# Will this change to a Trainium2 kernel pass its check?

The kernel runs 3 model parts in a row (starcoder3, gmlpb, pe) on the 8 cores of one Trainium2 chip. It is written with Tile and Bass and kept as a source tree under src/, which a build step joins into one file. The check builds it, runs it in the instruction-level simulator with the race detector on, and compares the outputs with a reference. The source before the change passes.

## The change

~~~diff
--- a/src/star/attend.py
+++ b/src/star/attend.py
@@ -1,7 +1,7 @@
 from src.common import softmax
 from src.common.clock import Ring
 from src.common.plan import region
-from src.star.config import TILES, EARLY
+from src.star.config import TILES
 UNITS = [(t, h) for t in range(TILES) for h in range(3)]
 def place(s):
     f = region(s, "F")
@@ -19,7 +19,7 @@
     r0, nb = span(t)
     n, pe = nb * 128, s.pe
     b, ps = ring.take(pe)
-    need = [s.m["qk", p, j] for p in range(1 if t < EARLY else 2) for j in (None, h)]
+    need = [s.m["qk", p, j] for p in range(1 if t < 3 else 2) for j in (None, h)]
     pe.wait(*need, s.m["diag"], s.m["edge"], s.m["ident"])
     pe.e.matmul(ps[:, :n], lhsT=s.q[:, h, t * 128 : (t + 1) * 128], rhs=s.k[:, r0 * 128 : r0 * 128 + n], start=True, stop=False)
     if t >= 3:
@@ -36,7 +36,7 @@
     s.m["p", u] = softmax.finish(s, s.m["started", u], s.soft)
 def turn(s, u, ring):
     t, h = UNITS[u]
-    clock = s.dve if u % 2 and t < EARLY else s.act
+    clock = s.act
     if h == 0:
         s.pT_now, s.m["pT"] = s.pT.open(), []
     i, pT, credit = s.pT_now
--- a/src/star/config.py
+++ b/src/star/config.py
@@ -2,7 +2,7 @@
 T, D = 640, 3072
 TILES = 5
 SCALE = 0.088388348
-PASSES = ((0, 256), (256, 384))
-EARLY = 2
+A, B = (0, 384), (384, 256)
+PASSES = (A, B)
 CHUNKS = ((0, 2), (2, 3))
 
--- a/src/star/first.py
+++ b/src/star/first.py
@@ -2,14 +2,14 @@
 from src.common.clock import Ring
 from src.common.kit import BF, F32, ALU, ACT
 from src.common.plan import region
-from src.star.config import N, TILES, D, EARLY
+from src.star.config import N, TILES, D
 def place(s):
     f, b, d = region(s, "F"), region(s, "B"), region(s, "D")
     s.x = Ring([f.take(f"xin{i}", [128, D]) for i in range(4)])
     s.wq = b.take("wq", [128, 24, 384])
     s.wk, s.wv = s.early.take("wk", [128, 24, 32]), s.early.take("wv", [128, 24, 32])
-    s.hT = (d.take("hTa", [128, 24, 256]), d.take("hTb", [128, 24, 384]))
-    s.ln_junk = region(s, "D", 24576).take("ln_junk", [128, D])
+    s.hT = (d.take("hTa", [128, 24, 384]), d.take("hTb", [128, 24, 256]))
+    s.ln_junk = region(s, "D", 18432).take("ln_junk", [128, D])
     s.gab = s.early.take("gab", [128, 2, 24], F32)
     s.ln_small = s.early.take("ln_small", [128, TILES, 44], F32)
 def load_first(s):
@@ -75,10 +75,10 @@
         s.m["turned", t].append((ring, b, ps, s.pe.mark(last)))
     s.x.give(i, s.m["turned", t][-1][3])
 def copy(s, t, clocks):
-    p, c = (0, t) if t < EARLY else (1, t - EARLY)
+    p, c = (0, t) if t < 3 else (1, t - 3)
     for piece, (ring, b, ps, done) in enumerate(s.m["turned", t]):
         clock = clocks[piece]
-        clock.wait(done, s.m["ln_sums"] if p else None)
+        clock.wait(done, s.m["ln_sums"])
         out = s.hT[p][:, piece * 8 : piece * 8 + 8, c * 128 : (c + 1) * 128]
         src = half(ps).rearrange("p (k t) -> p k t", k=8)
         s.m["raw", p, piece, c] = clock.mark(clock.e.copy(out, src) if clock is s.act else clock.e.tensor_copy(out, src))
@@ -87,11 +87,11 @@
     s.dve.wait(s.m["tables_raw"])
     for i, t in enumerate((s.ga, s.ba)):
         s.m["gab"] = s.dve.mark(s.dve.e.tensor_copy(s.gab[:, i], t))
-def gain(s, p, turns):
+def gain(s, p, helper):
     s.m["h", p] = []
     for k in range(24):
-        e = turns[k % len(turns)]
-        e.wait(s.m["gab"], *(s.m["raw", p, k // 8, c] for c in range((EARLY, TILES - EARLY)[p])))
+        e = helper if k % 4 == 3 else s.pool
+        e.wait(s.m["gab"], *(s.m["raw", p, k // 8, c] for c in range((3, 2)[p])))
         h, g, b = s.hT[p][:, k], s.gab[:, 0, k : k + 1], s.gab[:, 1, k : k + 1]
         ins = e.e.activation(h, h, ACT.Identity, bias=b, scale=g) if e is s.act else e.e.tensor_scalar(h, h, g, b, ALU.mult, ALU.add)
         s.m["h", p].append(e.mark(ins))
--- a/src/star/order.py
+++ b/src/star/order.py
@@ -19,43 +19,44 @@
     first.sum_on_act(s, 2)
     first.normalise(s, 0)
     first.stats(s, 1)
+    first.squares_on_act(s, 2)
     wide, A, D = B(4, 5, 6, 7, 0, 1, 2, 3), s.act, s.dve
     first.turn(s, 0, wide)
-    first.copy(s, 0, (A, A, A))
     first.load_rest(s)
-    first.widen_gain(s)
     first.normalise(s, 1)
     first.turn(s, 1, wide)
-    first.copy(s, 1, (D, D, D))
-    first.squares_on_act(s, 2)
-    qkv.own_weights(s)
-    first.gain(s, 0, (s.pool, s.pool, s.pool, A))
-    accs = [B(j).take(s.pe) for j in range(4)]
+    first.copy(s, 0, (D, D, D))
     first.stats_from_sums(s, 2)
     first.normalise(s, 2)
-    first.stats(s, 3)
+    first.turn(s, 2, wide)
+    first.copy(s, 1, (A, A, A))
+    first.copy(s, 2, (A, D, A))
+    qkv.own_weights(s)
+    first.widen_gain(s)
+    first.gain(s, 0, s.act)
+    accs = [B(j).take(s.pe) for j in range(4)]
     for k in range(24):
         qkv.chunk(s, 0, k, accs)
-        if k == 2:
-            s.m["tables"] = rope.tables(s, s.raw_tables, s.m["tables_raw"], 5, 64, True, s.wide, s.turn_ring, (s.cos, s.sin))
-        if k == 6:
-            first.turn(s, 2, s.turn_ring)
-            first.copy(s, 2, (A, A, A))
+        if k == 0:
+            first.stats(s, 3)
+        if k == 4:
             first.normalise(s, 3)
-            first.stats(s, 4)
-            first.normalise(s, 4)
-        if k == 14:
             first.turn(s, 3, s.turn_ring)
             first.copy(s, 3, (A, A, A))
-    first.turn(s, 4, s.turn_ring)
-    first.copy(s, 4, (A, D, A))
-    vectors.turn(s, s.turn_ring)
-    s.m["rows_gone"] = [(s.dve, s.dve.n), (s.pe, s.pe.n)]
-    qkv.send_kv(s, 0, *accs[3], B(3))
+            first.stats(s, 4)
+        if k == 12:
+            first.normalise(s, 4)
+            first.turn(s, 4, s.turn_ring)
+            first.copy(s, 4, (A, A, A))
+            vectors.turn(s, s.turn_ring)
+            qkv.scale_bias(s)
+        if k == 16:
+            s.m["tables"] = rope.tables(s, s.raw_tables, s.m["tables_raw"], 5, 64, True, s.wide, s.turn_ring, (s.cos, s.sin))
     out.load(s, s.pid["sp"])
     up.load(s)
-    first.gain(s, 1, (D, s.pool, A, D, s.pool, D, A, D))
-    qkv.scale_bias(s)
+    s.m["rows_gone"] = [(s.dve, s.dve.n), (s.pe, s.pe.n)]
+    first.gain(s, 1, s.dve)
+    qkv.send_kv(s, 0, *accs[3], B(3))
     s.preload(ACT.Exp)
     for j in range(3):
         qkv.evacuate(s, 0, j, *accs[j], B(j))
@@ -63,17 +64,22 @@
     accs = B(0, 1)
     s.score_ring, s.flip_ring, s.mix_ring = B(2, 3, 4), B(5, 6), B(7)
     qkv.send_kv(s, 1, *next(qkv.block(s, 1, None, accs)), accs)
+    for part in qkv.block(s, 1, 0, accs):
+        pass
+    qkv.evacuate(s, 1, 0, *part, accs)
+    qkv.rotate(s, 1, 0, s.flip_ring)
+    qkv.receive_kv(s, 0)
+    qkv.rotate(s, 0, None, s.flip_ring)
+    qkv.turn_v(s, (0, 1, 2), s.flip_ring)
     units = _units(s)
-    for j in range(3):
-        for third, part in enumerate(qkv.block(s, 1, j, accs)):
-            if third == 0 and j < 2:
-                qkv.receive_kv(s, j)
-                qkv.rotate(s, j, None, s.flip_ring)
-                qkv.turn_v(s, ((0, 1), (2, 3, 4))[j], s.flip_ring)
-            if (j, third) != (0, 0):
-                next(units)
+    for j in (1, 2):
+        for part in qkv.block(s, 1, j, accs):
+            next(units)
         qkv.evacuate(s, 1, j, *part, accs)
         qkv.rotate(s, 1, j, s.flip_ring)
+    qkv.receive_kv(s, 1)
+    qkv.rotate(s, 1, None, s.flip_ring)
+    qkv.turn_v(s, (3, 4), s.flip_ring)
     s.attention = units
 def _small_loads(s):
     raw = Count(s.tc, "tables_raw")
@@ -97,6 +103,8 @@
 def back(s):
     B = s.banks.ring
     wo = B(0, 1)
+    for _ in range(5):
+        next(s.attention)
     for t in range(5):
         for third, _ in enumerate(out.tile(s, t, wo)):
             next(s.attention, None)
@@ -109,11 +117,11 @@
     s.m["mixall_read"] = [(s.pe, s.pe.n)]
     attention_over = [(s.pe, s.pe.n), (s.dve, s.dve.n), (s.act, s.act.n), (s.pool, s.pool.n), *s.m["mix_read"]]
     ring = B(2, 3, 4)
+    up.block(s, 0, 0, ring)
     norm2.turn(s, 2, s.flip_ring)
-    up.block(s, 0, 0, ring)
-    norm2.turn(s, 3, s.flip_ring)
     norm2.normalise(s, 4)
     up.block(s, 0, 1, ring)
+    norm2.turn(s, 3, s.flip_ring)
     up.block(s, 0, 2, ring)
     norm2.turn(s, 4, s.flip_ring)
     down.send_residual(s)
--- a/src/star/qkv.py
+++ b/src/star/qkv.py
@@ -4,7 +4,7 @@
 from src.common.kit import F32, ALU, ACT
 from src.common.plan import region
 from src.common.vectors import col
-from src.star.config import N, SCALE, T, PASSES, EARLY
+from src.star.config import N, SCALE, T, PASSES
 def place(s):
     g = s.g
     s.q, s.k, s.vT, s.v = (g.take(n, sh) for n, sh in (("q", [128, 3, T]), ("k", [128, T]), ("vT", [128, T]), ("v", [128, 5, 128])))
@@ -87,7 +87,7 @@
     s.dve.wait(s.m["vec"])
     s.m["vec"] = s.dve.mark(s.dve.e.tensor_scalar(s.bq_scaled, s.vec_cols[:, s.vec_at[N + "b_q"] :][:, :3], SCALE, None, ALU.mult))
 def turn_v(s, tiles, ring):
-    p = 0 if tiles[0] < EARLY else 1
+    p = 0 if tiles[0] < 3 else 1
     i, ps = ring.take(s.pe)
     s.pe.wait(s.m["vT", p])
     for c, t in enumerate(tiles):
~~~

## Review

The diff moves ln_junk from offset 24576 to 18432 of region D, reorders first.py's turns and makes the copies wait on ln_sums for every tile. From src/star/first.py around those hunks: what waits guard ln_junk, xin and the sums, and which engine does each step?

~~~text
$ cat -n src/star/first.py | sed -n '1,80p'
1	from src.common.banks import half
2	from src.common.clock import Ring
3	from src.common.kit import BF, F32, ALU, ACT
4	from src.common.plan import region
5	from src.star.config import N, TILES, D, EARLY
6	def place(s):
7	    f, b, d = region(s, "F"), region(s, "B"), region(s, "D")
8	    s.x = Ring([f.take(f"xin{i}", [128, D]) for i in range(4)])
9	    s.wq = b.take("wq", [128, 24, 384])
10	    s.wk, s.wv = s.early.take("wk", [128, 24, 32]), s.early.take("wv", [128, 24, 32])
11	    s.hT = (d.take("hTa", [128, 24, 256]), d.take("hTb", [128, 24, 384]))
12	    s.ln_junk = region(s, "D", 24576).take("ln_junk", [128, D])
13	    s.gab = s.early.take("gab", [128, 2, 24], F32)
14	    s.ln_small = s.early.take("ln_small", [128, TILES, 44], F32)
15	def load_first(s):
16	    s.m["x"], s.m["wq"] = {}, []
17	    for t in range(3):
18	        _load_x(s, t)
19	    by_partition = lambda n: s.ins[N + n].rearrange("(p k) n -> p k n", p=128)
20	    s.m["wkv"] = [s.stream.load(t, by_partition(n)) for t, n in ((s.wk, "w_k"), (s.wv, "w_v"))]
21	    _load_wq(s, 0)
22	def load_rest(s):
23	    _load_x(s, 3)
24	    _load_wq(s, 1)
25	    _load_x(s, 4)
26	    _load_wq(s, 2)
27	    _load_wq(s, 3)
28	def _load_wq(s, g):
29	    k = slice(6 * g, 6 * g + 6)
30	    s.m["wq"] += [s.stream.load(s.wq[:, k], s.ins[N + "w_q"].rearrange("(p k) n -> p k n", p=128)[:, k])] * 6
31	def _load_x(s, t):
32	    i, slot, free = s.x.open()
33	    cuts = (0, D // 2, D) if t == 0 else (0, D)
34	    src = s.ins[N + "x"][t * 128 : (t + 1) * 128, :]
35	    s.m["x"][t] = (i, slot, [s.stream.load(slot[:, a:b], src[:, a:b], free) for a, b in zip(cuts, cuts[1:])])
36	def stats(s, t):
37	    dve, act, (_, x, loaded), sm = s.dve, s.act, s.m["x"][t], s.ln_small[:, t]
38	    for k in range(6):
39	        dve.wait(loaded[-1] if k > 2 else loaded[0])
40	        last = dve.e.bn_stats(sm[:, 6 * k : 6 * k + 6], x[:, k * 512 : (k + 1) * 512])
41	    dve.wait(dve.mark(last))
42	    mv = dve.mark(dve.e.bn_aggr(sm[:, 36:38], sm[:, 0:36].rearrange("p (a b) -> p a b", b=6)))
43	    act.wait(mv, s.m["eps"])
44	    s.m["ln_sd", t] = act.mark(act.e.activation(sm[:, 38:39], sm[:, 37:38], ACT.Sqrt, bias=s.eps, scale=1.0))
45	def sum_on_act(s, t):
46	    act, (_, x, loaded), sm = s.act, s.m["x"][t], s.ln_small[:, t]
47	    act.wait(*loaded)
48	    s.m["ln_sum"] = act.mark(act.e.activation(s.ln_junk, x, ACT.Copy, accum_out=sm[:, 40:41]))
49	def squares_on_act(s, t):
50	    act, (_, x, _), sm = s.act, s.m["x"][t], s.ln_small[:, t]
51	    act.wait(s.m["ln_sum"])
52	    s.m["ln_sums"] = act.mark(act.e.activation(s.ln_junk, x, ACT.Square, accum_out=sm[:, 41:42]))
53	def stats_from_sums(s, t):
54	    dve, act, sm = s.dve, s.act, s.ln_small[:, t]
55	    dve.wait(s.m["ln_sums"])
56	    dve.wait(dve.mark(dve.e.tensor_scalar(sm[:, 36:38], sm[:, 40:42], 1.0 / D, None, ALU.mult)))
57	    minus_var = dve.mark(dve.e.scalar_tensor_tensor(sm[:, 42:43], sm[:, 36:37], sm[:, 36:37], sm[:, 37:38], ALU.mult, ALU.subtract))
58	    act.wait(minus_var)
59	    s.m["ln_sd", t] = act.mark(act.e.activation(sm[:, 38:39], sm[:, 42:43], ACT.Sqrt, bias=s.eps, scale=-1.0))
60	def normalise(s, t):
61	    dve, (i, x, _), sm = s.dve, s.m["x"][t], s.ln_small[:, t]
62	    dve.wait(s.m["ln_sd", t])
63	    dve.wait(dve.mark(dve.e.reciprocal(sm[:, 39:40], sm[:, 38:39])))
64	    for piece in range(3):
65	        c = x[:, piece * 1024 : (piece + 1) * 1024]
66	        s.m["xn", t] = dve.mark(dve.e.tensor_scalar(c, c, sm[:, 36:37], sm[:, 39:40], ALU.subtract, ALU.mult))
67	def turn(s, t, ring):
68	    i, x, _ = s.m["x"][t]
69	    x, s.m["turned", t] = x.rearrange("p (q k) -> p k q", k=24), []
70	    for piece in range(3):
71	        b, ps = ring.take(s.pe)
72	        s.pe.wait(s.m["xn", t], s.m["ident"])
73	        for k in range(8):
74	            last = s.pe.e.transpose(half(ps)[:, k * 128 : (k + 1) * 128], x[:, piece * 8 + k], s.c["ident"])
75	        s.m["turned", t].append((ring, b, ps, s.pe.mark(last)))
76	    s.x.give(i, s.m["turned", t][-1][3])
77	def copy(s, t, clocks):
78	    p, c = (0, t) if t < EARLY else (1, t - EARLY)
79	    for piece, (ring, b, ps, done) in enumerate(s.m["turned", t]):
80	        clock = clocks[piece]
~~~

Every ln_junk writer is on Act, and the DVE's stats_from_sums waits on ln_sums; hT sizes imply byte offsets whose units are still unseen. From the order.py hunks: what surrounds the reordered steps, and which rings and marks does the front use?

~~~text
$ cat -n src/star/order.py | sed -n '1,80p'
1	from src.common import consts, fold, rope, vectors
2	from src.common.clock import Count
3	from src.common.kit import ACT
4	from src.gmlp import plan as gplan
5	from src.pe import plan as eplan
6	from src.star import attend, down, first, norm2, out, qkv, up
7	from src.star.config import N
8	def front(s):
9	    B = s.banks.ring
10	    s.m["eps"] = s.dve.mark(s.dve.e.memset(s.eps, 1e-5))
11	    first.load_first(s)
12	    _small_loads(s)
13	    s.preload(ACT.Sqrt)
14	    vectors.load(s)
15	    consts.build(s)
16	    fold.build(s)
17	    s.turn_ring = B(5, 6, 7)
18	    first.stats(s, 0)
19	    first.sum_on_act(s, 2)
20	    first.normalise(s, 0)
21	    first.stats(s, 1)
22	    wide, A, D = B(4, 5, 6, 7, 0, 1, 2, 3), s.act, s.dve
23	    first.turn(s, 0, wide)
24	    first.copy(s, 0, (A, A, A))
25	    first.load_rest(s)
26	    first.widen_gain(s)
27	    first.normalise(s, 1)
28	    first.turn(s, 1, wide)
29	    first.copy(s, 1, (D, D, D))
30	    first.squares_on_act(s, 2)
31	    qkv.own_weights(s)
32	    first.gain(s, 0, (s.pool, s.pool, s.pool, A))
33	    accs = [B(j).take(s.pe) for j in range(4)]
34	    first.stats_from_sums(s, 2)
35	    first.normalise(s, 2)
36	    first.stats(s, 3)
37	    for k in range(24):
38	        qkv.chunk(s, 0, k, accs)
39	        if k == 2:
40	            s.m["tables"] = rope.tables(s, s.raw_tables, s.m["tables_raw"], 5, 64, True, s.wide, s.turn_ring, (s.cos, s.sin))
41	        if k == 6:
42	            first.turn(s, 2, s.turn_ring)
43	            first.copy(s, 2, (A, A, A))
44	            first.normalise(s, 3)
45	            first.stats(s, 4)
46	            first.normalise(s, 4)
47	        if k == 14:
48	            first.turn(s, 3, s.turn_ring)
49	            first.copy(s, 3, (A, A, A))
50	    first.turn(s, 4, s.turn_ring)
51	    first.copy(s, 4, (A, D, A))
52	    vectors.turn(s, s.turn_ring)
53	    s.m["rows_gone"] = [(s.dve, s.dve.n), (s.pe, s.pe.n)]
54	    qkv.send_kv(s, 0, *accs[3], B(3))
55	    out.load(s, s.pid["sp"])
56	    up.load(s)
57	    first.gain(s, 1, (D, s.pool, A, D, s.pool, D, A, D))
58	    qkv.scale_bias(s)
59	    s.preload(ACT.Exp)
60	    for j in range(3):
61	        qkv.evacuate(s, 0, j, *accs[j], B(j))
62	        qkv.rotate(s, 0, j, s.turn_ring)
63	    accs = B(0, 1)
64	    s.score_ring, s.flip_ring, s.mix_ring = B(2, 3, 4), B(5, 6), B(7)
65	    qkv.send_kv(s, 1, *next(qkv.block(s, 1, None, accs)), accs)
66	    units = _units(s)
67	    for j in range(3):
68	        for third, part in enumerate(qkv.block(s, 1, j, accs)):
69	            if third == 0 and j < 2:
70	                qkv.receive_kv(s, j)
71	                qkv.rotate(s, j, None, s.flip_ring)
72	                qkv.turn_v(s, ((0, 1), (2, 3, 4))[j], s.flip_ring)
73	            if (j, third) != (0, 0):
74	                next(units)
75	        qkv.evacuate(s, 1, j, *part, accs)
76	        qkv.rotate(s, 1, j, s.flip_ring)
77	    s.attention = units
78	def _small_loads(s):
79	    raw = Count(s.tc, "tables_raw")
80	    for t, n in ((s.ga, "g_a"), (s.ba, "b_a")):
~~~

order.py lines 8 to 77 showed the front. The order.py hunk changes which V tiles are turned together, and the qkv.py hunk the tile bound by which turn_v picks its pass: how do chunk, send_kv, receive_kv, block and evacuate place their data, which pass widths do they assume, and what do they wait on?

~~~text
$ cat -n src/star/qkv.py | sed -n '1,80p'
1	from src.common import rope
2	from src.common.banks import half
3	from src.common.clock import Ring
4	from src.common.kit import F32, ALU, ACT
5	from src.common.plan import region
6	from src.common.vectors import col
7	from src.star.config import N, SCALE, T, PASSES, EARLY
8	def place(s):
9	    g = s.g
10	    s.q, s.k, s.vT, s.v = (g.take(n, sh) for n, sh in (("q", [128, 3, T]), ("k", [128, T]), ("vT", [128, T]), ("v", [128, 5, 128])))
11	    at = g.at_ - g.first
12	    s.rope_s = Ring([g.take(f"rope_s{i}", [128, 384]) for i in range(4)])
13	    s.rope_a, s.rope_b = (Ring([g.take(f"rope_{n}{i}", [128, 384]) for i in range(2)]) for n in "ab")
14	    s.x2s = region(s, "G", at).take("x2s", [80, 8, 384])
15	    c = region(s, "B", 18432)
16	    s.wkv_own = c.take("wkv_own", [128, 24, 64])
17	    s.kv_own = [c.take(f"kv_own{p}", [128, n // 2]) for p, (_, n) in enumerate(PASSES)]
18	    s.kv_all = [c.take(f"kv_all{p}", [128, 2, 2, n // 2]) for p, (_, n) in enumerate(PASSES)]
19	def own_weights(s):
20	    s.dve.wait(*s.m["wkv"])
21	    for i, w in enumerate((s.wk, s.wv)):
22	        s.m["wkv_own"] = s.dve.mark(s.dve.e.tensor_copy(s.wkv_own[:, :, 32 * i : 32 * i + 32], w))
23	def _kv(s, p, k, ps):
24	    n = PASSES[p][1] // 2
25	    w = s.wkv_own[:, k]
26	    for h in range(2):
27	        last = s.pe.e.matmul(ps[64 * h : 64 * h + 64, :n], lhsT=w, rhs=s.hT[p][:, k, h * n : (h + 1) * n], start=k == 0, stop=k == 23)
28	    return last
29	def chunk(s, p, k, accs):
30	    pe = s.pe
31	    pe.wait(s.m["h", p][k], s.m["wkv_own"], s.m["wq"][k])
32	    n = PASSES[p][1]
33	    last = _kv(s, p, k, accs[3][1])
34	    if k == 23:
35	        s.m["kv", p] = pe.mark(last)
36	    for j in range(3):
37	        last = pe.e.matmul(accs[j][1][:, :n], lhsT=s.wq[:, k, j * 128 : (j + 1) * 128], rhs=s.hT[p][:, k], start=k == 0, stop=k == 23)
38	        if k == 23:
39	            s.m["acc", p, j] = pe.mark(last)
40	def block(s, p, j, ring):
41	    pe = s.pe
42	    n = PASSES[p][1]
43	    i, ps = ring.take(pe)
44	    for k in range(24):
45	        pe.wait(s.m["h", p][k])
46	        if j is None:
47	            last = _kv(s, p, k, ps)
48	        else:
49	            last = pe.e.matmul(ps[:, :n], lhsT=s.wq[:, k, j * 128 : (j + 1) * 128], rhs=s.hT[p][:, k], start=k == 0, stop=k == 23)
50	        if j is not None and k % 8 == 7 and k < 23:
51	            yield
52	    s.m[("kv", p) if j is None else ("acc", p, j)] = pe.mark(last)
53	    yield i, ps
54	def send_kv(s, p, i, ps, ring):
55	    n = PASSES[p][1] // 2
56	    s.dve.wait(s.m["kv", p])
57	    mark = s.dve.mark(s.dve.e.tensor_copy(s.kv_own[p], ps[:, :n]))
58	    ring.give(i, mark)
59	    def parts_of(rank):
60	        to = slice(32 * (rank % 4), 32 * (rank % 4) + 32)
61	        return [(s.kv_all[p][to, v, h], s.kv_own[p][64 * h + 32 * v : 64 * h + 32 * v + 32, :]) for v in range(2) for h in range(2)]
62	    s.m["kv_all", p] = s.exchange.to_group(f"kv{p}", parts_of, [mark])
63	    s.m["kv_read", p] = s.exchange.read
64	def receive_kv(s, p):
65	    act, (t0, n) = s.act, PASSES[p]
66	    act.wait(s.m["kv_all", p], s.m["vec"])
67	    whole = s.kv_all[p].rearrange("p v h t -> p v (h t)")
68	    slot, k = s.rope_s.take(act)
69	    mark = act.mark(act.e.activation(k[:, :n], whole[:, 0], ACT.Identity, bias=col(s, N + "b_k"), scale=1.0))
70	    s.m["raw_qk", p, None] = (slot, k, mark)
71	    s.m["vT", p] = act.mark(act.e.activation(s.vT[:, t0 : t0 + n], whole[:, 1], ACT.Identity, bias=col(s, N + "b_v"), scale=1.0))
72	def evacuate(s, p, j, i, ps, ring):
73	    n, act = PASSES[p][1], s.act
74	    act.wait(s.m["acc", p, j], s.m["vec"])
75	    slot, q = s.rope_s.take(act)
76	    mark = act.mark(act.e.activation(q[:, :n], ps[:, :n], ACT.Identity, bias=s.bq_scaled[:, j : j + 1], scale=SCALE))
77	    ring.give(i, mark)
78	    s.m["raw_qk", p, j] = (slot, q, mark)
79	def rotate(s, p, j, ring):
80	    slot, q, mark = s.m["raw_qk", p, j]
~~~

The qkv.py lines take widths from PASSES, and order.py interleaves units with pass-one blocks. Hazards: ln_junk or hTb bytes in region D, wide or turn_ring banks, units reaching tile 3 before pass one's K and V, tables_raw counts, row memory reuse. From attend.py in the diff: which q, K, V and p marks does each unit demand, and when?

~~~text
$ cat -n src/star/attend.py | sed -n '1,80p'
1	from src.common import softmax
2	from src.common.clock import Ring
3	from src.common.plan import region
4	from src.star.config import TILES, EARLY
5	UNITS = [(t, h) for t in range(TILES) for h in range(3)]
6	def place(s):
7	    f = region(s, "F")
8	    s.soft = softmax.rings(f, "sm", 512)
9	    s.pT = Ring([f.take(f"pT{i}", [128, 4, 3, 128]) for i in range(2)])
10	    s.mix = [f.take(f"mix{t}", [128, 3, 128]) for t in range(TILES)]
11	    e = region(s, "E")
12	    s.mixall = [e.take(f"mixall{t}", [128, 8, 3, 128]) for t in range(TILES)]
13	    s.m["mix_read"] = []
14	def span(t):
15	    first = 0 if t < 4 else 1
16	    return first, t + 1 - first
17	def scores(s, u, ring):
18	    t, h = UNITS[u]
19	    r0, nb = span(t)
20	    n, pe = nb * 128, s.pe
21	    b, ps = ring.take(pe)
22	    need = [s.m["qk", p, j] for p in range(1 if t < EARLY else 2) for j in (None, h)]
23	    pe.wait(*need, s.m["diag"], s.m["edge"], s.m["ident"])
24	    pe.e.matmul(ps[:, :n], lhsT=s.q[:, h, t * 128 : (t + 1) * 128], rhs=s.k[:, r0 * 128 : r0 * 128 + n], start=True, stop=False)
25	    if t >= 3:
26	        pe.e.matmul(ps[:, :128], lhsT=s.c["ident"], rhs=s.c["edge"], start=False, stop=False)
27	    last = pe.e.matmul(ps[:, n - 128 : n], lhsT=s.c["ident"], rhs=s.c["diag"], start=False, stop=True)
28	    s.m["s", u] = (b, ps, n, pe.mark(last))
29	def start(s, u, ring):
30	    b, ps, n, mark = s.m["s", u]
31	    if u == 0:
32	        for e in (s.dve, s.act):
33	            e.wait(s.m["rows_gone"])
34	    s.m["started", u] = softmax.start(s, b, ps, n, mark, ring, s.soft)
35	def finish(s, u):
36	    s.m["p", u] = softmax.finish(s, s.m["started", u], s.soft)
37	def turn(s, u, ring):
38	    t, h = UNITS[u]
39	    clock = s.dve if u % 2 and t < EARLY else s.act
40	    if h == 0:
41	        s.pT_now, s.m["pT"] = s.pT.open(), []
42	    i, pT, credit = s.pT_now
43	    clock.wait(*credit)
44	    nb = span(t)[1]
45	    s.m["pT"].append(softmax.turn(s, *s.m["p", u], nb, pT[:, :nb, h], ring, clock, s.soft))
46	def product(s, t, ring):
47	    r0, nb = span(t)
48	    pe = s.pe
49	    slot, pT, _ = s.pT_now
50	    b, ps = ring.take(pe)
51	    pe.wait(*s.m["pT"], *(s.m["v", r0 + k] for k in range(nb)))
52	    for k in range(nb):
53	        last = pe.e.matmul(ps[:, :384], lhsT=s.v[:, r0 + k], rhs=pT[:, k], start=k == 0, stop=k == nb - 1)
54	    done = pe.mark(last)
55	    s.pT.give(slot, done)
56	    s.dve.wait(done)
57	    mark = s.dve.mark(s.dve.e.tensor_copy(s.mix[t], ps[:, :384].rearrange("p (h t) -> p h t", h=3)))
58	    ring.give(b, mark)
59	    s.m["mix", t] = mark
60	def send(s, t):
61	    s.m["mixall", t] = s.exchange.gather(f"mix{t}", s.mixall[t], s.mix[t], "R p h t -> S p R h t", [s.m["mix", t]])
62	    s.m["mix_read"].append(s.exchange.read)
~~~

The earlier order.py lines stopped at 80. How does _units advance, and how does the out.tile loop interleave it?

~~~text
$ cat -n src/star/order.py | sed -n '78,150p'
78	def _small_loads(s):
79	    raw = Count(s.tc, "tables_raw")
80	    for t, n in ((s.ga, "g_a"), (s.ba, "b_a")):
81	        raw.add(s.act.e.dma_start(out=t, in_=s.ins[N + n].rearrange("(p k) -> p k", p=128)), 16)
82	    for t, n in zip(s.raw_tables, ("cos", "sin")):
83	        s.m["tables_raw"] = raw.add(s.act.e.dma_start(out=t, in_=s.ins[N + n].rearrange("(p t) w -> p t w", p=128)), 16)
84	def _units(s):
85	    for u in range(18):
86	        if u < 15:
87	            attend.scores(s, u, s.score_ring)
88	            attend.start(s, u, s.score_ring)
89	        if u >= 3 and u % 3 == 2:
90	            attend.product(s, (u - 5) // 3, s.mix_ring)
91	            attend.send(s, (u - 5) // 3)
92	        if 1 <= u < 16:
93	            attend.finish(s, u - 1)
94	        if 2 <= u < 17:
95	            attend.turn(s, u - 2, s.flip_ring)
96	        yield
97	def back(s):
98	    B = s.banks.ring
99	    wo = B(0, 1)
100	    for t in range(5):
101	        for third, _ in enumerate(out.tile(s, t, wo)):
102	            next(s.attention, None)
103	            if t in (2, 3) and third == 0:
104	                norm2.turn(s, t - 2, s.flip_ring)
105	        norm2.send_stats(s, t)
106	        if t:
107	            norm2.normalise(s, t - 1)
108	    s.preload(ACT.Gelu_apprx_tanh)
109	    s.m["mixall_read"] = [(s.pe, s.pe.n)]
110	    attention_over = [(s.pe, s.pe.n), (s.dve, s.dve.n), (s.act, s.act.n), (s.pool, s.pool.n), *s.m["mix_read"]]
111	    ring = B(2, 3, 4)
112	    norm2.turn(s, 2, s.flip_ring)
113	    up.block(s, 0, 0, ring)
114	    norm2.turn(s, 3, s.flip_ring)
115	    norm2.normalise(s, 4)
116	    up.block(s, 0, 1, ring)
117	    up.block(s, 0, 2, ring)
118	    norm2.turn(s, 4, s.flip_ring)
119	    down.send_residual(s)
120	    for m in range(3, 6):
121	        up.block(s, 0, m, ring)
122	    down.load(s, [s.m["h2", 4], *s.m["mixall_read"], *(s.m["acc", 1, j] for j in range(3)), s.m["vT", 1], s.m["kv_read", 1]])
123	    gplan.load_first(s, attention_over)
124	    down.add_bias(s)
125	    s.down_ring = B(5, 6, 7, 0)
126	    for m in range(6):
127	        up.block(s, 1, m, ring)
128	        if m == 4:
129	            for t in range(2):
130	                down.partial(s, 0, t, s.down_ring, (s.dve, s.act)[t % 2])
131	            down.send(s, 0, 0, 2)
132	    up_over = [(s.pe, s.pe.n), (s.act, s.act.n)]
133	    for t in (2, 3):
134	        down.partial(s, 0, t, s.down_ring, (s.dve, s.act)[t % 2])
135	    down.send(s, 0, 2, 2)
136	    gplan.load_second(s, up_over, s.m["got", 0])
137	    eplan.load_early(s, up_over)
138	    s.bulk = iter([(0, 4)] + [(j, t) for j in range(1, 6) for t in range(5)])
139	    fill(s, 1)
140	    down.send(s, 0, 4, 1)
141	    fill(s, 2)
142	    down.own(s, 0, range(4), s.down_ring, s.act)
143	def fill(s, n):
144	    for _ in range(n):
145	        j, t = next(s.bulk, (None, None))
146	        if j is None:
147	            return
148	        down.partial(s, j, t, s.down_ring, s.act)
~~~

The region sizes of D are still unseen, and ln_junk moves inside it by the first.py hunk. What unit do region offsets use, and which regions overlap which others in the plan that first.py imports?

~~~text
$ cat -n src/common/plan.py | sed -n '1,60p'
1	from src.common.arena import Region
2	from src.common.kit import KB
3	SPANS = {
4	    "G": (0, 30),
5	    "A": (30, 66),
6	    "B": (66, 102),
7	    "C": (102, 120),
8	    "D": (120, 150),
9	    "E": (150, 180),
10	    "F": (180, 206),
11	}
12	def region(s, span, first=0, last=None):
13	    a, b = SPANS[span]
14	    return Region(s.arena, a * KB + first, a * KB + last if last else b * KB)
~~~

plan.py showed D at kilobytes 120 to 150, so hTa fills 0 to 18432 and ln_junk 18432 to 24576 inside the new hTb, whose copies wait on ln_sums. From that plan: which modules place other tiles in D, E, F or the early part, and at which offsets?

~~~text
$ grep -rnE 'region\(|early|EARLY|Exchange\(|s\.wide\b|raw_tables|\.rows\b|class Exchange|def to_group|def gather' src
src/pe/plan.py:7:    f, a, c, b = region(s, "F"), region(s, "A"), region(s, "C", 6144), region(s, "B")
src/pe/plan.py:22:    s.ejunk = region(s, "F", 24 * 1024 + 1792).take("ejunk", [128, 128])
src/pe/plan.py:24:    s.elm = region(s, "E", 28672).take("elm", [48, D])
src/pe/plan.py:25:    s.ebo = region(s, "F", 24 * 1024 + 1536).take("ebo", [1, 128])
src/pe/plan.py:28:    g = region(s, "G", 2304, 4864)
src/pe/plan.py:31:    q = region(s, "G", s.xown_byte, s.xown_byte + 4096)
src/pe/plan.py:32:    r = region(s, "G", s.xown_byte + 8192, s.q_byte)
src/pe/plan.py:33:    s.ewide = [r.take("ewide0", [128, TILES, 128]), region(s, "A", 30592).take("ewide1", [128, TILES, 128])]
src/pe/plan.py:36:    s.etmp = Ring([region(s, "A", 3072 * i).take(f"etmp{i}", [128, 2, T], F32) for i in range(2)])
src/pe/plan.py:37:    s.espread = region(s, "A", 17408).take("espread", [128, 2, T], F32)
src/pe/plan.py:39:    s.ehilo, s.erows = q.take("ehilo", [128, TILES, 2, 2]), region(s, "A", 14336).take("erows", [2, 2, T])
src/pe/plan.py:41:def load_early(s, after):
src/schedule.py:30:    g = s.g = region(s, "G")
src/schedule.py:38:    early = s.early = region(s, "B", 28 * 1024)
src/schedule.py:39:    s.wide = [early.take(f"wide{i}", [128, 5, 128]) for i in range(2)]
src/schedule.py:40:    s.raw_tables = [early.take(n + "_raw", [128, 5, 64]) for n in ("cos", "sin")]
src/common/state.py:17:        self.exchange = Exchange(tc, self.pool)
src/common/plan.py:12:def region(s, span, first=0, last=None):
src/common/exchange.py:6:class Exchange:
src/common/exchange.py:31:    def gather(self, name, out, in_, pattern, after=(), **sizes):
src/common/exchange.py:38:    def to_group(self, name, parts_of, after=()):
src/gmlp/plan.py:5:    f, c, a = region(s, "F"), region(s, "C", 6144), region(s, "A")
src/gmlp/plan.py:8:    d = region(s, "D")
src/gmlp/plan.py:10:    old = region(s, "G", s.xown_byte)
src/gmlp/plan.py:19:    s.rows_a, s.rows_c = d.take("rows_a", [128, 1024]), region(s, "D", 28672).take("rows_c", [128, 1024])
src/gmlp/plan.py:20:    s.y1 = region(s, "D", 27648).take("y1", [64, 512])
src/star/down.py:8:    s.wd = region(s, "B").take("wd", [128, 6, D])
src/star/down.py:9:    e = region(s, "E")
src/star/down.py:11:    s.bd80 = region(s, "E").take("bd80", [80, D])
src/star/down.py:12:    s.part = [region(s, "E", 10240).take("part0", [128, TILES, 512]), one, e.take("part2", [128, TILES, 1536])]
src/star/down.py:13:    s.got = [region(s, "G", s.xown_byte).take("got0", [128, TILES, 512])]
src/star/down.py:14:    d = region(s, "D")
src/star/down.py:16:    s.y0 = region(s, "C").take("y0", [80, D])
src/star/first.py:5:from src.star.config import N, TILES, D, EARLY
src/star/first.py:7:    f, b, d = region(s, "F"), region(s, "B"), region(s, "D")
src/star/first.py:10:    s.wk, s.wv = s.early.take("wk", [128, 24, 32]), s.early.take("wv", [128, 24, 32])
src/star/first.py:12:    s.ln_junk = region(s, "D", 24576).take("ln_junk", [128, D])
src/star/first.py:13:    s.gab = s.early.take("gab", [128, 2, 24], F32)
src/star/first.py:14:    s.ln_small = s.early.take("ln_small", [128, TILES, 44], F32)
src/star/first.py:78:    p, c = (0, t) if t < EARLY else (1, t - EARLY)
(60 lines in all)
~~~

No tile of another module's opening steps was shown in D, but the grep was cut at 40 of 60 lines, so E, F and EARLY remain open. From that grep's exchange.py lines: can the wait for kv1, now issued after mix0's gather, be met by mix0's arrivals?

~~~text
$ cat -n src/common/exchange.py | sed -n '1,75p'
1	from concourse.replica_groups import CoreAddress, get_dma_mask_from_physical, logical_to_physical_core_id
2	from src.common.clock import Count
3	ALL = [list(range(8))]
4	LANES = 6
5	ROOT_TOTAL = 96
6	class Exchange:
7	    def __init__(self, tc, pool):
8	        self.tc, self.pool, self.n = tc, pool, 0
9	        self.lanes = [Count(tc, f"sent{i}") for i in range(LANES)]
10	        self.last = [None] * LANES
11	    def _lane(self):
12	        i = self.n % LANES
13	        self.n += 1
14	        self.pool.wait(self.last[i])
15	        return i, self.lanes[i]
16	    def _send(self, name, out, in_, after, sizes, **form):
17	        arrived = Count(self.tc, "x_" + name)
18	        barrier = {} if self.n else dict(bir_kernel_barrier=ALL)
19	        i, lane = self._lane()
20	        self.pool.wait(*after)
21	        self.pool.e.remote_dma_broadcast_einops(out, in_, arrived.sem, lane.sem, sizes=sizes or None, **form, **barrier)
22	        self.last[i] = self.read = lane.expect(self.pool.e.remote_dma_broadcast_local_sem_inc)
23	        return arrived.expect(16)
24	    def signal(self, name, after=()):
25	        arrived = Count(self.tc, "x_" + name)
26	        i, lane = self._lane()
27	        self.pool.wait(*after)
28	        ins = self.pool.e.remote_sem_update_broadcast(arrived.sem, lane.sem).ins
29	        self.last[i] = lane.expect(ins.local_sem_inc())
30	        return arrived.expect(ins.remote_sem_inc())
31	    def gather(self, name, out, in_, pattern, after=(), **sizes):
32	        return self._send(name, out, in_, after, sizes, repeat=pattern)
33	    def scatter(self, name, out, in_, pattern, after=(), **sizes):
34	        return self._send(name, out, in_, after, sizes, rearrange=pattern)
35	    def to_root(self, name, parts_of, after=()):
36	        n = len(parts_of(0))
37	        return self._direct(name, lambda rank: [(0, out, in_) for out, in_ in parts_of(rank)], 16 * n, ROOT_TOTAL * n, after, True)
38	    def to_group(self, name, parts_of, after=()):
39	        near = lambda rank: [(4 * (rank // 4) + r, out, in_) for out, in_ in parts_of(rank) for r in range(4)]
40	        n = 16 * len(near(0))
41	        return self._direct(name, near, n, n, after, False)
42	    def _direct(self, name, sends_of, most, total, after, to_root):
43	        arrived = Count(self.tc, "x_" + name)
44	        i, lane = self._lane()
45	        local, arrivals = {}, [0] * 8
46	        for arm in self.pool.e.switch_core_id():
47	            for count, n in after:
48	                self.pool.e.wait_ge(count.sem, n)
49	            rank, base = arm.logical % 8, arm.logical - arm.logical % 8
50	            engines = 0
51	            for to, out, in_ in sends_of(rank):
52	                phys = logical_to_physical_core_id(base + to, arm.node_id_4)
53	                peer, mask = CoreAddress.from_physical(phys), get_dma_mask_from_physical(arm.pa.phys, phys)
54	                self.pool.e.remote_dma(out, in_, arrived.sem, lane.sem, peer.pnc, peer.rid, mask)
55	                engines += mask.bit_count()
56	                if rank not in local:
57	                    arrivals[to] += mask.bit_count()
58	            local[rank] = engines
59	            if engines < most:
60	                self.pool.e.nop().then_inc(lane.sem, most - engines)
61	            if to_root and rank:
62	                self.pool.e.nop().then_inc(arrived.sem, total)
63	        assert all(a == total or not a for a in arrivals), arrivals
64	        self.last[i] = self.read = lane.expect(most)
65	        return arrived.expect(total)
~~~

The grep's matches past its 40 lines stay unseen. Which remaining lines of src/star place tiles in the spans E, F, A and C, and does any line outside the diff use EARLY?

~~~text
$ grep -rnE '= region\(s, "[AECF]"|EARLY|PASSES|rows_gone|\.take\("(rows|vec|up|wo|wu|wup)|def rings' src
src/pe/plan.py:7:    f, a, c, b = region(s, "F"), region(s, "A"), region(s, "C", 6144), region(s, "B")
src/pe/plan.py:22:    s.ejunk = region(s, "F", 24 * 1024 + 1792).take("ejunk", [128, 128])
src/pe/plan.py:24:    s.elm = region(s, "E", 28672).take("elm", [48, D])
src/pe/plan.py:25:    s.ebo = region(s, "F", 24 * 1024 + 1536).take("ebo", [1, 128])
src/pe/plan.py:37:    s.espread = region(s, "A", 17408).take("espread", [128, 2, T], F32)
src/common/vectors.py:10:    s.vec_rows = region.take("vec_rows", [128, 128])
src/common/vectors.py:11:    s.vec_cols = region.take("vec_cols", [128, 128], F32)
src/common/softmax.py:9:def rings(region, name, width):
src/gmlp/plan.py:5:    f, c, a = region(s, "F"), region(s, "C", 6144), region(s, "A")
src/gmlp/plan.py:7:    s.wout = [c.take("wout0", [128, 12, 512]), a.take("wout1", [128, 12, 512])]
src/gmlp/plan.py:19:    s.rows_a, s.rows_c = d.take("rows_a", [128, 1024]), region(s, "D", 28672).take("rows_c", [128, 1024])
src/star/down.py:9:    e = region(s, "E")
src/star/down.py:11:    s.bd80 = region(s, "E").take("bd80", [80, D])
src/star/down.py:16:    s.y0 = region(s, "C").take("y0", [80, D])
src/star/first.py:5:from src.star.config import N, TILES, D, EARLY
src/star/first.py:7:    f, b, d = region(s, "F"), region(s, "B"), region(s, "D")
src/star/first.py:78:    p, c = (0, t) if t < EARLY else (1, t - EARLY)
src/star/first.py:94:        e.wait(s.m["gab"], *(s.m["raw", p, k // 8, c] for c in range((EARLY, TILES - EARLY)[p])))
src/star/config.py:5:PASSES = ((0, 256), (256, 384))
src/star/config.py:6:EARLY = 2
src/star/order.py:53:    s.m["rows_gone"] = [(s.dve, s.dve.n), (s.pe, s.pe.n)]
src/star/up.py:6:    s.wu = region(s, "A").take("wu", [128, 24, 768])
src/star/attend.py:4:from src.star.config import TILES, EARLY
src/star/attend.py:7:    f = region(s, "F")
src/star/attend.py:11:    e = region(s, "E")
src/star/attend.py:22:    need = [s.m["qk", p, j] for p in range(1 if t < EARLY else 2) for j in (None, h)]
src/star/attend.py:33:            e.wait(s.m["rows_gone"])
src/star/attend.py:39:    clock = s.dve if u % 2 and t < EARLY else s.act
src/star/qkv.py:7:from src.star.config import N, SCALE, T, PASSES, EARLY
src/star/qkv.py:17:    s.kv_own = [c.take(f"kv_own{p}", [128, n // 2]) for p, (_, n) in enumerate(PASSES)]
src/star/qkv.py:18:    s.kv_all = [c.take(f"kv_all{p}", [128, 2, 2, n // 2]) for p, (_, n) in enumerate(PASSES)]
src/star/qkv.py:24:    n = PASSES[p][1] // 2
src/star/qkv.py:32:    n = PASSES[p][1]
src/star/qkv.py:42:    n = PASSES[p][1]
src/star/qkv.py:55:    n = PASSES[p][1] // 2
src/star/qkv.py:65:    act, (t0, n) = s.act, PASSES[p]
src/star/qkv.py:73:    n, act = PASSES[p][1], s.act
src/star/qkv.py:81:    t0, n = PASSES[p]
src/star/qkv.py:90:    p = 0 if tiles[0] < EARLY else 1
src/star/out.py:6:    c, g = region(s, "C"), s.g
(42 lines in all)
~~~

exchange.py lines 16 to 23 and 42 to 65 showed a Count per exchange name, so mix0 cannot meet kv1's wait. EARLY's shown users are in files the diff edits. The back hunk of order.py moves norm2's normalise of tile 4 before its turn of tile 3: which slots, waits and regions do norm2's lines show?

~~~text
$ grep -rnE . src/star/norm2.py
1:from src.common import norm
2:from src.common.banks import half
3:from src.common.clock import Ring
4:from src.common.kit import F32, ALU
5:from src.common.plan import region
6:from src.common.vectors import col
7:from src.star.config import N, TILES, D
8:def place(s):
9:    t = region(s, "G", 2304, 2304 + 2560)
10:    s.norm_st = t.take("norm_st", [128, TILES, 2], F32)
11:    s.norm_got = [t.take(f"norm_got{i}", [128, 8, 2], F32) for i in range(TILES)]
12:    s.norm_c = [t.take(f"norm_c{i}", [128, 7], F32) for i in range(TILES)]
13:    s.hn = Ring([t.take(f"hn{i}", [128, 384]) for i in range(2)])
14:    s.hown = [s.g.take(f"hown{i}", [128, 3, 128]) for i in range(TILES)]
15:    s.h2 = region(s, "D").take("h2", [128, TILES, 8, 3, 128])
16:def send_stats(s, t):
17:    s.m["stats", t] = s.exchange.gather(f"st{t}", s.norm_got[t], s.norm_st[:, t], "R p t -> S p R t", [s.m["x2", t]])
18:def normalise(s, t):
19:    dve, c = s.dve, s.norm_c[t]
20:    norm.finish1(s, s.norm_got[t], c, D, s.m["stats", t])
21:    slot, hn = s.hn.take(dve)
22:    mark = dve.mark(dve.e.tensor_scalar(hn, s.x2[:, t], c[:, 0:1], c[:, 3:4], ALU.subtract, ALU.mult))
23:    s.m["hn", t] = (slot, hn, mark)
24:def turn(s, t, ring):
25:    pe = s.pe
26:    slot, hn, mark = s.m["hn", t]
27:    b, ps = ring.take(pe)
28:    pe.wait(mark)
29:    for m in range(3):
30:        last = pe.e.transpose(half(ps)[:, m * 128 : (m + 1) * 128], hn[:, m * 128 : (m + 1) * 128], s.c["ident"])
31:    done = pe.mark(last)
32:    s.hn.give(slot, done)
33:    s.dve.wait(done)
34:    for m in range(3):
35:        mark = s.dve.mark(s.dve.e.tensor_scalar(s.hown[t][:, m], half(ps)[:, m * 128 : (m + 1) * 128], col(s, N + "g_m", m), col(s, N + "b_m", m), ALU.mult, ALU.add))
36:    ring.give(b, mark)
37:    s.m["h2", t] = s.exchange.gather(f"h{t}", s.h2[:, t], s.hown[t], "R p h t -> S p R h t", [mark])
38:    s.m["h_read"] = [*s.m.get("h_read", []), s.exchange.read]
~~~

The attend.py hunk hands every turn to Act, and attend.py lines 7 and 8 place the softmax rings in F, where first.py line 8 places xin. Which engines write and read those rings in softmax.py, how many slots are there, and what returns a slot?

~~~text
$ grep -rnE . src/common/softmax.py
1:from src.common.banks import half
2:from src.common.clock import Ring
3:from src.common.kit import BF, F32, ALU, ACT, AX
4:class Rings:
5:    def __init__(self, region, name, width):
6:        self.e = Ring([region.take(f"{name}_e{i}", [128, width]) for i in range(3)])
7:        self.p = Ring([region.take(f"{name}_p{i}", [128, width]) for i in range(3)])
8:        self.c = Ring([region.take(f"{name}_c{i}", [128, 8], F32) for i in range(4)])
9:def rings(region, name, width):
10:    return Rings(region, name, width)
11:def start(s, b, ps, n, scored, ring, r):
12:    dve, act = s.dve, s.act
13:    ci, c = r.c.take(dve)
14:    dve.wait(scored)
15:    m = dve.mark(dve.e.tensor_reduce(c[:, 0:1], ps[:, :n], AX.X, ALU.max, negate=True))
16:    ei, e = r.e.take(act)
17:    act.wait(m)
18:    ex = act.mark(act.e.activation(e[:, :n], ps[:, :n], ACT.Exp, bias=c[:, 0:1], scale=1.0, accum_out=c[:, 1:2]))
19:    ring.give(b, ex)
20:    return ci, c, ei, e, n, ex
21:def finish(s, started, r):
22:    ci, c, ei, e, n, ex = started
23:    dve = s.dve
24:    dve.wait(ex)
25:    inv = dve.mark(dve.e.reciprocal(c[:, 2:3], c[:, 1:2]))
26:    pi, p = r.p.take(dve)
27:    dve.wait(inv)
28:    done = dve.mark(dve.e.tensor_scalar(p[:, :n], e[:, :n], c[:, 2:3], None, ALU.mult))
29:    r.e.give(ei, done)
30:    r.c.give(ci, done)
31:    return pi, p, done
32:def turn(s, pi, p, ready, nb, out, ring, clock, r):
33:    b, ps = ring.take(s.pe)
34:    s.pe.wait(ready, s.m["ident"])
35:    for k in range(nb):
36:        last = s.pe.e.transpose(half(ps)[:, k * 128 : (k + 1) * 128], p[:, k * 128 : (k + 1) * 128], s.c["ident"])
37:    done = s.pe.mark(last)
38:    r.p.give(pi, done)
39:    clock.wait(done)
40:    src = half(ps)[:, : nb * 128].rearrange("p (b t) -> p b t", t=128)
(44 lines in all)
~~~

The rotations and V turns now cover passes of 384 and 256 tokens, and turn_v receives tiles 0 to 2 together; qkv.py was read up to line 80. What do rotate and turn_v wait on, and what table, bank and tile offsets do they use?

~~~text
$ cat -n src/star/qkv.py | sed -n '79,105p'
79	def rotate(s, p, j, ring):
80	    slot, q, mark = s.m["raw_qk", p, j]
81	    t0, n = PASSES[p]
82	    out = s.k[:, t0 : t0 + n] if j is None else s.q[:, j, t0 : t0 + n]
83	    turned = rope.apply(s, s.c["rot_half"], s.m["rot_half"], q[:, :n], mark, s.cos[:, t0 : t0 + n], s.sin[:, t0 : t0 + n], s.m["tables"], out, ring, [s.rope_a, s.rope_b])
84	    s.rope_s.give(slot, turned)
85	    s.m["qk", p, j] = turned
86	def scale_bias(s):
87	    s.dve.wait(s.m["vec"])
88	    s.m["vec"] = s.dve.mark(s.dve.e.tensor_scalar(s.bq_scaled, s.vec_cols[:, s.vec_at[N + "b_q"] :][:, :3], SCALE, None, ALU.mult))
89	def turn_v(s, tiles, ring):
90	    p = 0 if tiles[0] < EARLY else 1
91	    i, ps = ring.take(s.pe)
92	    s.pe.wait(s.m["vT", p])
93	    for c, t in enumerate(tiles):
94	        last = s.pe.e.transpose(half(ps)[:, c * 128 : (c + 1) * 128], s.vT[:, t * 128 : (t + 1) * 128], s.c["ident"])
95	    done = s.pe.mark(last)
96	    s.dve.wait(done)
97	    n = len(tiles)
98	    mark = s.dve.mark(s.dve.e.tensor_copy(s.v[:, tiles[0] : tiles[0] + n], half(ps)[:, : n * 128].rearrange("p (t f) -> p t f", t=n)))
99	    ring.give(i, mark)
100	    for t in tiles:
101	        s.m["v", t] = mark
~~~

norm2.py line 13 showed two hn slots: tile 4 reuses tile 2's, returned by the turn that still precedes it. softmax.py lines 11 to 40 showed c written on DVE and Act, p on DVE, e on Act. qkv.py lines 79 to 101 showed rotate following PASSES, turn_v following the tiles it is given, and the marks they use. up.py's reads and rope.tables' engines were not read. Does the changed kernel pass?

## Verdict

1. The change makes the passes 384 and 256 tokens, moves ln_junk, and reorders the front, attention and up steps.
2. Region D: hTa fills 24*384*2 = 18432 bytes, ln_junk 18432 to 24576, hTb 18432 to 30720. Of the two hT tiles, ln_junk lies inside hTb alone. Its writers (first.py 48, 52) run on Act; hTb's copies are on Act and wait on ln_sums, set before the first copy.
3. Tile 2's x is normalised after DVE waits on ln_sums (line 55). Region F: rows_gone precedes pass one's gain, as before, and follows the last turn and vectors.turn; softmax's first writers, DVE and Act, wait on it (attend.py 31-33).
4. Banks: turns 0, 1 and 2 make nine takes from a ring of eight banks; bank 4 is returned by copy 0, issued before turn 2 and dependent on turn 0.
5. Units 0 to 5 are issued before the wait for pass one's K and V; they reach tile 1 and product 0. Tile 3 starts at unit 9, in back. Tiles 0 to 2 need pass 0 alone, which covers 384 tokens.
6. mix0 is sent before kv1 is awaited, but exchange.py 17 and 43 give each name its own Count.
7. norm2: tile 4 takes the hn slot that turn 2 returned.
8. Open: up.block's reads; CHUNKS (0,2) likely means tiles 0 and 1, sent earlier. The engines of rope.tables are also unread. The heaviest risk, ln_junk, is closed.

Forecast: passes.

## The check

~~~text
tile_stack_starcoder3_gmlpb_pe.py: 39 modules, 1756 lines
Relative error of output 0 in the simulator: 5.228e-03
Relative error of output 1 in the simulator: 7.730e-03
Relative error of output 2 in the simulator: 8.410e-03
1 passed
~~~

## What the pass rests on

The check passed all three outputs. The diff's gain hunk makes pass zero wait on three tiles' raw marks, and copy of tile 2 uses Act for two pieces while Pool gains. In the changed first.py, which other wait would order those accesses?

~~~text
$ cat -n src/star/first.py | sed -n '77,100p'
77	def copy(s, t, clocks):
78	    p, c = (0, t) if t < 3 else (1, t - 3)
79	    for piece, (ring, b, ps, done) in enumerate(s.m["turned", t]):
80	        clock = clocks[piece]
81	        clock.wait(done, s.m["ln_sums"])
82	        out = s.hT[p][:, piece * 8 : piece * 8 + 8, c * 128 : (c + 1) * 128]
83	        src = half(ps).rearrange("p (k t) -> p k t", k=8)
84	        s.m["raw", p, piece, c] = clock.mark(clock.e.copy(out, src) if clock is s.act else clock.e.tensor_copy(out, src))
85	        ring.give(b, s.m["raw", p, piece, c])
86	def widen_gain(s):
87	    s.dve.wait(s.m["tables_raw"])
88	    for i, t in enumerate((s.ga, s.ba)):
89	        s.m["gab"] = s.dve.mark(s.dve.e.tensor_copy(s.gab[:, i], t))
90	def gain(s, p, helper):
91	    s.m["h", p] = []
92	    for k in range(24):
93	        e = helper if k % 4 == 3 else s.pool
94	        e.wait(s.m["gab"], *(s.m["raw", p, k // 8, c] for c in range((3, 2)[p])))
95	        h, g, b = s.hT[p][:, k], s.gab[:, 0, k : k + 1], s.gab[:, 1, k : k + 1]
96	        ins = e.e.activation(h, h, ACT.Identity, bias=b, scale=g) if e is s.act else e.e.tensor_scalar(h, h, g, b, ALU.mult, ALU.add)
97	        s.m["h", p].append(e.mark(ins))
~~~

Marks and waits in first.py all go through the clock module imported at its top. How do wait and mark become semaphore instructions, and is a wait already met dropped?

~~~text
$ cat -n src/common/clock.py | sed -n '1,80p'
1	class Count:
2	    def __init__(self, tc, name):
3	        self.name, self.sem, self.n = name, tc.alloc_semaphore(name), 0
4	    def add(self, ins, by=1):
5	        ins.then_inc(self.sem, by)
6	        return self.expect(by)
7	    def expect(self, by):
8	        self.n += by
9	        return (self, self.n)
10	class Clock(Count):
11	    def __init__(self, tc, engine, name):
12	        super().__init__(tc, name)
13	        self.e, self.seen = engine, {}
14	    def wait(self, *marks):
15	        for mark in marks:
16	            if mark is None:
17	                continue
18	            if isinstance(mark, list):
19	                self.wait(*mark)
20	                continue
21	            count, n = mark
22	            if self.seen.get(count.name, 0) < n:
23	                self.e.wait_ge(count.sem, n)
24	                self.seen[count.name] = n
25	    def mark(self, ins):
26	        return self.add(ins)
27	class Ring:
28	    def __init__(self, slots):
29	        self.slots, self.credit, self.n = slots, [[] for _ in slots], 0
30	    def take(self, clock):
31	        i, slot, marks = self.open()
32	        clock.wait(*marks)
33	        return i, slot
34	    def open(self):
35	        i = self.n % len(self.slots)
36	        self.n += 1
37	        marks, self.credit[i] = self.credit[i], None
38	        assert marks is not None, "the slot's last readers come later in the program"
39	        return i, self.slots[i], marks
40	    def give(self, i, *marks):
41	        self.credit[i] = [*(self.credit[i] or []), *marks]
~~~

clock.py lines 14 to 24 showed that Clock.wait issues a wait for each mark passed to it, dropping those already seen. In first.py line 94, pass zero now covers three tiles, and Act writes tile 2's pieces 0 and 2. Does dropping that third tile from the wait leave Pool's in-place gain without any order against Act's copies?

Line 94 of first.py makes each gain of pass zero wait for the three tiles' copies of its own piece (k // 8) into hTa. Pool scales columns 0 to 384 in place, and tile 2's columns 256 to 384 come from Act for pieces 0 and 2. Pool's wait on gab reaches DVE's copy of piece 1, since widen_gain follows it on DVE, but not Act's two copies. With two tiles in the wait, Pool waits on Act just up to tile 1's copy, so the detector should find Act's write and Pool's access to hTa unordered.

~~~diff
--- a/src/star/first.py
+++ b/src/star/first.py
@@ -91,7 +91,7 @@
     s.m["h", p] = []
     for k in range(24):
         e = helper if k % 4 == 3 else s.pool
-        e.wait(s.m["gab"], *(s.m["raw", p, k // 8, c] for c in range((3, 2)[p])))
+        e.wait(s.m["gab"], *(s.m["raw", p, k // 8, c] for c in range((2, 2)[p])))
         h, g, b = s.hT[p][:, k], s.gab[:, 0, k : k + 1], s.gab[:, 1, k : k + 1]
         ins = e.e.activation(h, h, ACT.Identity, bias=b, scale=g) if e is s.act else e.e.tensor_scalar(h, h, g, b, ALU.mult, ALU.add)
         s.m["h", p].append(e.mark(ins))
~~~

Data race: the race detector likely reports a RaceCondition on hTa between Act's copy of tile 2 at first.py line 84 and Pool's gain at line 96.

~~~text
tile_stack_starcoder3_gmlpb_pe.py: 39 modules, 1756 lines
E   concourse.bass_interp.WorkerRaceCondition: Worker process crashed during simulation: 1 (exit code 1), 2 (exit code 1), 3 (exit code 1), 4 (exit code 1), 5 (exit code 1), 6 (exit code 1), 7 (exit code 1), 8 (exit code 1)
E   Worker 1 raised bass_rust.RaceCondition: Single-core race (core 0)
E   READ(timed_kernel/hTa_129) without proper synchronization with prior op WRITE(timed_kernel/hTa_129) which is Activation instruction #14, but this READ is only synchronized with Activation instructions through #11.
E   Prior Instruction I-548 : ACT TensorCopy wait:S[pe]>=7 out=[dt.bfloat16@timed_kernel/hTa_129_set+256:[[9216, 128], [384, 8], [1, 128]]] in=[dt.bfloat16@bank2_set:[[1024, 128], [1, 1024]]]  update:S[act]++1 layer=timed_kernel
E   Current Instruction I-562 :  PL TensorScalarPtr wait:S[act]>=7 out=[dt.bfloat16@timed_kernel/hTa_129_set:[[9216, 128], [1, 384]]] in=[dt.bfloat16@timed_kernel/hTa_129_set:[[9216, 128], [1, 384]], dt.float32@timed_kernel/gab_132_set:[[48, 128], [1, 1]], dt.float32@timed_kernel/gab_132_set+24:[[48, 128], [1, 1]]] op0=AluOpType.mult reverse0=False op1=AluOpType.add reverse1=False apply_transpose=False is_tensor_scalar_addr=False is_scalar_tensor_tensor=False is_tensor_tensor_scan=False negate_second_output=False  update:S[pool]++1 layer=timed_kernel
E   Prior WRITE AP: PhysicalAccessPattern(ap=[[9216, 128], [384, 8], [1, 128]], offset=256, dtype=dt.bfloat16, dynamic_ap_info=None, memref='timed_kernel/hTa_129', memsetref='timed_kernel/hTa_129_set', shape_register=None, bass_ap=None)
E   Current READ AP: PhysicalAccessPattern(ap=[[9216, 128], [1, 384]], offset=0, dtype=dt.bfloat16, dynamic_ap_info=None, memref='timed_kernel/hTa_129', memsetref='timed_kernel/hTa_129_set', shape_register=None, bass_ap=None)
E   Shadow view of prior WRITE:240
E   Shadow view of current READ:256
E   Prior Instruction Traceback:
E     File "test_sim_stack_starcoder3_gmlpb_pe.py", line 1161, in test_tile_stack_starcoder3_gmlpb_pe
E       _rtest()
E     File "test_sim_stack_starcoder3_gmlpb_pe.py", line 867, in test_tile_stack_starcoder3_gmlpb_pe
E       _ret = tile_stack_starcoder3_gmlpb_pe_kernel(tc, ins, outs)
E     File "src/main.py:17, in tile_stack_starcoder3_gmlpb_pe_kernel
E       schedule__run(tc, {k: whole(v) for k, v in ins.items()}, [whole(o) for o in outs])
E     File "src/schedule.py:22, in schedule__run
E       star_order__front(s)
E     File "src/star/order.py:33, in star_order__front
E       star_first__copy(s, 2, (A, D, A))
E     File "src/star/first.py:84, in star_first__copy
E       s.m["raw", p, piece, c] = clock.mark(clock.e.copy(out, src) if clock is s.act else clock.e.tensor_copy(out, src))
E   Current Instruction Traceback:
E     File "test_sim_stack_starcoder3_gmlpb_pe.py", line 1161, in test_tile_stack_starcoder3_gmlpb_pe
E       _rtest()
E     File "test_sim_stack_starcoder3_gmlpb_pe.py", line 867, in test_tile_stack_starcoder3_gmlpb_pe
E       _ret = tile_stack_starcoder3_gmlpb_pe_kernel(tc, ins, outs)
E     File "src/main.py:17, in tile_stack_starcoder3_gmlpb_pe_kernel
E       schedule__run(tc, {k: whole(v) for k, v in ins.items()}, [whole(o) for o in outs])
E     File "src/schedule.py:22, in schedule__run
E       star_order__front(s)
E     File "src/star/order.py:36, in star_order__front
E       star_first__gain(s, 0, s.act)
E     File "src/star/first.py:96, in star_first__gain
E       ins = e.e.activation(h, h, common_kit__ACT.Identity, bias=b, scale=g) if e is s.act else e.e.tensor_scalar(h, h, g, b, common_kit__ALU.mult, common_kit__ALU.add)
E   caused by RuntimeError: in instruction I-562: OpDebugInfo(OpDebugInfoData { op_name: None, tensorizer_id: None, filename: Some("tile_stack_starcoder3_gmlpb_pe.py"), lineno: Some(768), bass_funcname: Some("star_first__gain"), kernel_name: Some("test_tile_stack_starcoder3_gmlpb_pe:timed_kernel"), 
E   (The other workers' errors are in this exception's `raised`, and on stderr.)
1 failed
~~~

## Why

In src/star/first.py, line 94 of the changed kernel makes each pass-zero gain wait on three tiles' copies of its piece, matching the 384 columns of hTa; that kernel passed. With two tiles in that wait, the race detector raised a RaceCondition on hTa: Pool's gain (line 96) read columns 0 to 384, synchronized with Act only through #11, while Act's copy of tile 2 (line 84) was #14. The runs do not isolate ln_junk's new place, rows_gone, the unit order or the hn slots. To carry away: in the source before the change and in the changed kernel, both of which passed, each gain waited on its piece's copy from every tile of its pass; the version whose pass-zero wait left out tile 2 failed on hTa.

Read before the verdict: src/star/first.py:1-80, src/star/order.py:1-80, src/star/qkv.py:1-80, src/star/attend.py:1-80, src/star/order.py:78-150, src/common/plan.py:1-60, src/common/exchange.py:1-75, src/star/qkv.py:79-105.
